# Will this change to a Trainium2 kernel pass its check?

The kernel runs 3 model parts in a row (opt350, modernb, gemma1b) on the 8 cores of one Trainium2 chip. It is written with Tile and Bass and kept as a source tree under src/, which a build step joins into one file. The check builds it, runs it in the instruction-level simulator with the race detector on, and compares the outputs with a reference. The source before the change passes.

## The change

~~~diff
--- a/src/common/ahead.py
+++ b/src/common/ahead.py
@@ -4,8 +4,7 @@
     duo = duo or cx.ring.take(pe)[1]
     rhs = cx.ones[:].unsqueeze(1).to_broadcast([128, 4, 128])
     for _ in range(n):
-        last = pe.eng.matmul(duo[:, 0:512], lhsT=cx.ones[:], rhs=rhs, start=True, stop=True)
-    return pe.tick(last)
+        pe.eng.matmul(duo[:, 0:512], lhsT=cx.ones[:], rhs=rhs, start=True, stop=True)
 def load_table(cx, function):
     act = cx.act
     act.see(cx.marks["ones"])
--- a/src/common/lanes.py
+++ b/src/common/lanes.py
@@ -10,6 +10,8 @@
         return (self.sem, self.n)
     def last(self):
         return (self.sem, self.n)
+    def here(self):
+        return self.tick(self.eng.wait_ge(*self.last()))
     def see(self, *marks):
         for mark in marks:
             if isinstance(mark, list):
--- a/src/common/section.py
+++ b/src/common/section.py
@@ -15,8 +15,11 @@
     def free(self, marks, *tensors):
         self.closer.see(*marks)
         self.close(tensors)
+def gate(cx, name):
+    with section(cx, name):
+        return cx.pool.here()
 @contextmanager
-def section(cx, name, closer=None):
+def section(cx, name, closer=None, by_lanes=()):
     nc, closer = cx.nc, closer or cx.pool
     cx.in_order()
     before = {i.name for i in nc.all_instructions()}
@@ -30,7 +33,8 @@
         seen = names_in(i for i in nc.all_instructions() if i.name not in before)
         early = {ap.tensor.name for aps in state.done.values() for ap in aps}
         late = [t for t in cx.mem.tensors() if t.name in seen - early]
-        state.set(entered, [t for t in late if cx.mem.private(t)])
-        state.close([t for t in late if not cx.mem.private(t)])
+        private = {t.name for t in late if cx.mem.private(t)} | {t.name for t in by_lanes}
+        state.set(entered, [t for t in late if t.name in private])
+        state.close([t for t in late if t.name not in private])
     cx.in_order()
 
--- a/src/gemma1b/cache.py
+++ b/src/gemma1b/cache.py
@@ -1,27 +1,25 @@
 from src.common.consts import OUT, ROW, columns
 from src.common.rings import as_bf16
 from src.gemma1b.config import BLK, OWN
-def turn_keys(cx, t, s, ready):
-    pe, act, dve, ring = cx.pe, cx.act, cx.dve, cx.ring
-    pe.see(*ready)
-    marks = []
-    for f in (0, 1):
-        for g in (0, 16):
-            r, duo = ring.take(pe)
-            ends = []
-            for half, lane in ((0, act), (1, dve)):
-                blocks = range(g + 8 * half, min(g + 8 * half + 8, BLK))
-                if not blocks:
-                    continue
-                bank = as_bf16(duo)[:, half * 1024:half * 1024 + 128 * len(blocks)]
-                for i, b in enumerate(blocks):
-                    last = pe.eng.transpose(bank[:, i * 128:(i + 1) * 128], t.kst[:, b, f * 128:(f + 1) * 128], cx.ident[:])
-                lane.see(pe.tick(last))
-                out = t.kT[:, s, f, blocks[0]:blocks[-1] + 1, :].rearrange("p b c -> p (b c)")
-                ends.append(lane.tick(lane.eng.copy(out, bank) if lane is act else lane.eng.tensor_copy(out, bank)))
-            ring.give(r, *ends)
-            marks += ends
-    return marks
+TURNS = [(s, f, b) for s in range(OWN) for f in (0, 1) for b in range(BLK)]
+def turn_keys(cx, t, *lanes):
+    pe, ring = cx.pe, cx.ring
+    out = t.kT[:].rearrange("p s f b c -> p (s f b c)")
+    r, duo = ring.take(pe)
+    ends = []
+    for half, lane in enumerate(lanes):
+        lo = t.turned_keys
+        blocks = TURNS[lo:lo + 8]
+        t.turned_keys += len(blocks)
+        bank = as_bf16(duo)[:, half * 1024:half * 1024 + 128 * len(blocks)]
+        for i, (s, f, b) in enumerate(blocks):
+            pe.see(t.staged[s])
+            last = pe.eng.transpose(bank[:, i * 128:(i + 1) * 128], t.kst[s][:, b, f * 128:(f + 1) * 128], cx.ident[:])
+        lane.see(pe.tick(last))
+        cut = out[:, lo * 128:(lo + len(blocks)) * 128]
+        ends.append(lane.tick(lane.eng.copy(cut, bank) if lane is cx.act else lane.eng.tensor_copy(cut, bank)))
+    ring.give(r, *ends)
+    t.keys_turned += ends
 def clear_new(cx, t):
     pool = cx.pool
     pool.do(pool.eng.memset(t.knew[:], 0.0))
@@ -32,14 +30,12 @@
     pool = cx.pool
     for s in range(OWN):
         pool.do(pool.eng.memset(t.v[:, s, BLK, :], 0.0))
-def clear_pads(cx, t):
+def clear_pads(cx, t, ready):
     pool = cx.pool
-    pool.do(pool.eng.memset(t.wgate[:, :, 864:896], 0.0))
+    pool.see(*ready)
+    pool.tick(pool.eng.memset(t.wgate[:, :, 864:896], 0.0))
     pool.do(pool.eng.memset(t.wup[:, :, 864:896], 0.0))
-    return pool.last()
-def clear_down(cx, t):
-    pool = cx.pool
-    return pool.do(pool.eng.memset(t.wdown[96:128, 6, :], 0.0))
+    t.padded = pool.tick(pool.eng.memset(t.wdown[96:128, 6, :], 0.0))
 def gains(cx, t):
     dve = cx.dve
     at = ROW["gemma1b_g_a"][0]
--- a/src/gemma1b/layer.py
+++ b/src/gemma1b/layer.py
@@ -1,5 +1,5 @@
 from concourse import mybir
-from src.common.section import section
+from src.common.section import gate, section
 from src.common.stream import LIGHT
 from src.common.ahead import load_table
 from src.gemma1b import attention as att
@@ -12,29 +12,31 @@
 from src.modernb import plan as modernb_plan
 Exp = mybir.ActivationFunctionType.Exp
 Gelu = mybir.ActivationFunctionType.Gelu_apprx_tanh
+def keys(cx, g, t, after):
+    g.staged = [cx.stream.load(*plan.cache(cx, "k", s, g.kst[s][:]), after=[*after, t.east_free, t.wo_free]) for s in (0, 1)]
+def turn_waiting(cx, g):
+    for _ in range(2):
+        cache.turn_keys(cx, g, cx.act, cx.dve)
+def turn_norming(cx, g):
+    for lanes in ((cx.act, cx.act), (cx.act, cx.act), (cx.act,)):
+        cache.turn_keys(cx, g, *lanes)
 def key_weights(cx, g, t):
-    g.w.update(cx.stream.run(plan.projections(cx, g, ("wk", "wv")), after=[t.up_free]))
-def first_weights(cx, g, t):
-    with section(cx, "gemma1b_projections"):
+    with section(cx, "gemma1b_key_weights"):
+        g.w.update(cx.stream.run(plan.projections(cx, g, ("wk", "wv")), after=[cx.pool.here(), t.up_free]))
+def query_weights(cx, g, t):
+    with section(cx, "gemma1b_query_weights"):
         g.w.update(cx.stream.run(plan.projections(cx, g, ("wq",)), after=[t.down_free]))
-        g.k0 = cx.stream.load(*plan.cache(cx, "k", 0, g.kst[:]), after=[t.east_free])
-def turn_first(cx, g, t):
-    with section(cx, "gemma1b_keys0", cx.sp):
-        g.keys_turned = cache.turn_keys(cx, g, 0, [g.k0])
 def attention_weights(cx, g, m):
     with section(cx, "gemma1b_loads"):
+        m.w.update(cx.stream.run(modernb_plan.loads(cx, m, 3), after=[cx.pool.here()]))
         cache.clear_values(cx, g)
-        cache.clear_new(cx, g)
-        g.k1 = cx.stream.load(*plan.cache(cx, "k", 1, g.kst[:]), after=[*g.keys_turned, *m.kv_free])
-        m.w.update(cx.stream.run(modernb_plan.loads(cx, m, 3)))
-        g.values = [cx.stream.load(*plan.cache(cx, "v", s, g.v[:, s, 0:17, :])) for s in (0, 1)]
-        g.w["wo"] = cx.stream.load(*plan.rows(cx, "w_o", g.wo[:]), after=[m.heads_free])
-        cache.gains(cx, g)
-def turn_second(cx, g):
-    with section(cx, "gemma1b_keys1"):
-        cache.clear_pads(cx, g)
-        cache.clear_down(cx, g)
-        g.keys_turned += cache.turn_keys(cx, g, 1, [g.k1])
+        g.values = [cx.stream.load(*plan.cache(cx, "v", s, g.v[:, s, 0:17, :]), after=g.keys_turned) for s in (0, 1)]
+        g.w["wo"] = cx.stream.load(*plan.rows(cx, "w_o", g.wo[:]), after=[m.kv_used])
+def small(cx, g):
+    cache.clear_new(cx, g)
+    cache.gains(cx, g)
+def pads(cx, g, m):
+    cache.clear_pads(cx, g, [m.up_free, m.heads_free])
 def attention(cx, g, m):
     with section(cx, "gemma1b_attention"):
         load_table(cx, Exp)
@@ -42,8 +44,8 @@
         h = enter(cx, g, duo)
         cx.ring.give(r, h)
         cx.stream.limit, cx.stream.size = LIGHT
-        g.w.update(cx.stream.run(plan.mlp_in(cx, g), after=[m.up_free, g.tokens_in]))
-        g.w.update(cx.stream.run(plan.mlp_out(cx, g)))
+        g.w.update(cx.stream.run(plan.mlp_in(cx, g), after=[m.up_free, g.rows_sent]))
+        g.w.update(cx.stream.run(plan.mlp_out(cx, g), after=[m.q_used, m.heads_free]))
         q, v = heads(cx, g, *qkv(cx, g, g.w, [h]))
         r, duo, full = att.scores(cx, g, [q, *g.keys_turned])
         shifted = att.peak(cx, g, duo, full)
--- a/src/gemma1b/mlp.py
+++ b/src/gemma1b/mlp.py
@@ -17,7 +17,7 @@
     return dve.tick(dve.eng.tensor_tensor(out, t.hg[:], wide, ALU.mult))
 def gate_up(cx, t, w, ready):
     pe, act, dve, ring = cx.pe, cx.act, cx.dve, cx.ring
-    pe.see(*ready)
+    pe.see(t.padded, *ready)
     r, duo = ring.take(pe)
     full = []
     for b, name in ((0, "wgate"), (1, "wup")):
--- a/src/gemma1b/plan.py
+++ b/src/gemma1b/plan.py
@@ -4,17 +4,17 @@
 SMALL = 4608
 def place(cx):
     m = cx.mem
-    t = SimpleNamespace(w={})
+    t = SimpleNamespace(w={}, turned_keys=0, keys_turned=[])
     t.kT = m.place("g_kT", "east", 0, [128, OWN, 2, BLK, 128])
-    t.kst = m.place("g_kst", "east", 17408, [128, BLK, E])
+    t.kst = [m.place(f"g_kst{s}", "eastmid", 17408 + 8704 * s, [128, BLK, E]) for s in range(OWN)]
     t.v = m.place("g_v", "eastmid", 26112, [128, OWN, BLK + 1, E])
     t.wgate = m.place("g_wgate", "down", 0, [128, KT, HT * 128])
     t.wup = m.place("g_wup", "down", 16128, [128, KT, HT * 128])
     t.wk = m.place("g_wk", "up", 0, [128, KT, E])
     t.wv = m.place("g_wv", "up", 4608, [128, KT, E])
     t.wq = m.place("g_wq", "up", 9216, [128, KT, 1024])
-    t.wo = m.place("g_wo", "west", 14336, [128, 8, D])
-    t.wdown = m.place("g_wdown", "west", 32768, [128, HT, D])
+    t.wo = m.place("g_wo", "west", 0, [128, 8, D])
+    t.wdown = m.place("g_wdown", "west", 18432, [128, HT, D])
     at = SMALL
     def small(name, shape, dtype=F32):
         nonlocal at
--- a/src/modernb/layer.py
+++ b/src/modernb/layer.py
@@ -17,7 +17,7 @@
 def constants(cx, m, first):
     with section(cx, "modernb_constants", cx.sp):
         first()
-        cx.read_pids(cx.act)
+        cx.read_pids(cx.sp)
         r, duo = cx.ring.take(cx.pe)
         cx.ring.give(r, bands.finish(cx, m, m.edge, m.built, m.tables, duo))
         cx.marks["vcols"] = turn_vectors(cx, cx.later_vec, cx.side.take(cx.pe), N_FIRST, N_ROWS)
@@ -33,19 +33,18 @@
         mark = enter(cx, m, y0, ready, duo)
         cx.ring.give(r, mark, m.xT_mark)
         meanwhile()
-        qkv.keys_values(cx, m, m.w, [mark], [])
+        m.kv_used = qkv.keys_values(cx, m, m.w, [mark], [])
 def queries(cx, m):
-    with section(cx, "modernb_queries", cx.sp):
-        cx.read_pids(cx.sp)
+    with section(cx, "modernb_queries"):
         m.q_mark = qkv.queries(cx, m, m.w)
 def windows(cx, m, acc):
-    with section(cx, "modernb_windows", cx.sp):
+    with section(cx, "modernb_windows"):
         m.pad = cx.pool.tick(cx.pool.eng.memset(m.pT[:, 1152:1216], 0.0))
         m.opened = scores.open_scores(cx, m, [])
         open_sum(cx, m, acc, [])
         m.kv_free = [window.cut(cx, cx.dve, m, 0, 6), window.cut(cx, cx.act, m, 6, 6)]
 def attention(cx, m, acc):
-    with section(cx, "modernb_attention") as body:
+    with section(cx, "modernb_attention"):
         scores.close_scores(cx, m, m.opened, [m.kv_free[0], m.q_mark])
         scores.lower(cx, m)
         v = window.values(cx, m, [m.kv_free[1]])
@@ -56,12 +55,12 @@
         mixT = mix(cx, m, [*p, *v, m.pad])
         m.heads_free = add_heads(cx, m, m.w, acc, [mixT])
         m.h2_mark = second_norm(cx, m, acc, m.heads_free)
-        body.free([m.heads_free], m.wo)
-def feed(cx, m, acc):
-    with section(cx, "modernb_mlp") as body:
+def feed(cx, m, acc, first, meanwhile):
+    with section(cx, "modernb_mlp"):
+        first()
         hid = mlp.gate_up(cx, m, m.w, [m.h2_mark])
         m.up_free = cx.pe.last()
-        body.free([m.up_free], m.wgate, m.wup)
+        meanwhile()
         mlp.down(cx, m, m.w, acc, hid)
 def out(cx, m, acc):
     with section(cx, "modernb_out"):
--- a/src/modernb/qkv.py
+++ b/src/modernb/qkv.py
@@ -27,7 +27,8 @@
     pe.see(w["wv"])
     standing(cx, duo2, t.wv, t.hT, 4, OWN)
     read, turned = turn_by_position(cx, t, t.mine[:, 0:KT, :], t.kb, t.k1, t.k2, duo[:, 0:N], duo[:, 512:512 + N], k, tables)
-    act.see(standing(cx, duo2[:, 4 * OWN:], t.wv, t.hT, 2, OWN, first=4))
+    used = standing(cx, duo2[:, 4 * OWN:], t.wv, t.hT, 2, OWN, first=4)
+    act.see(used)
     copied = act.tick(act.eng.copy(t.mine[:, KT:2 * KT, :], duo2[:, 0:N].rearrange("p (j c) -> p j c", j=KT)))
     ring.give(r, read)
     ring.give(s, copied)
@@ -36,11 +37,13 @@
         copy = lane.eng.copy if lane is act else lane.eng.tensor_copy
         lane.tick(copy(t.first[:, tiles, :], t.mine[:, tiles, 0:EDGE]))
         lane.tick(copy(t.last[:, tiles, :], t.mine[:, tiles, OWN - EDGE:OWN]))
+    return used
 def queries(cx, t, w):
     ring, pe = cx.ring, cx.pe
     r, duo = ring.take(pe)
     q = project(cx, t.wq, t.hT, duo[:, 0:N], [w["wq"]])
     read, turned = turn_by_position(cx, t, t.qT[:], t.qb, t.q1, t.q2, duo[:, 0:N], duo[:, 512:512 + N], q, [])
     ring.give(r, read)
+    t.q_used = q
     return turned
 
--- a/src/opt350/ffn.py
+++ b/src/opt350/ffn.py
@@ -42,7 +42,8 @@
         for m in range(HT):
             if n == 0:
                 pe.see(ready[m], w[f"wdown{m // 4}"])
-            pe.eng.matmul(acc[0:OWN, cut], lhsT=t.hidT[:, m, 0:OWN], rhs=t.wdown[:, m, cut], start=False, stop=False)
+            last = pe.eng.matmul(acc[0:OWN, cut], lhsT=t.hidT[:, m, 0:OWN], rhs=t.wdown[:, m, cut], start=False, stop=False)
+    return pe.tick(last)
 def down_turned(cx, t, w, h, ready):
     pe, act, dve, ring = cx.pe, cx.act, cx.dve, cx.ring
     for g in (0, 2):
--- a/src/opt350/layer.py
+++ b/src/opt350/layer.py
@@ -32,37 +32,37 @@
     open_projection(cx, t, t.w, t.open[1])
 def project(cx, t, loads):
     with section(cx, "opt350_project"):
+        loads(cx.pool.here())
         r, acc = t.open
         marks = out_projection(cx, t, t.w, acc)
-        loads()
+        t.wo_free = marks[-1]
         warm(cx, 6, cx.side.take(cx.pe))
         s, duo = cx.ring.take(cx.pe)
         t.x1 = first_norm(cx, t, acc, marks, duo)
         cx.ring.give(r, t.scaled[0], t.scaled[1])
         cx.ring.give(s, *t.x1)
 def up_own(cx, t):
-    with section(cx, "opt350_up_own", cx.sp):
+    with section(cx, "opt350_up_own", cx.sp, by_lanes=[t.hidT]):
         cx.pe.see(*t.x1)
         t.hid_own = hidden(cx, t, t.w, t.x1T[:], 0, 1, [])
 def peers(cx, t, loads):
-    with section(cx, "opt350_peers") as body:
+    with section(cx, "opt350_peers", by_lanes=[t.hidT, t.wdown]):
+        loads(cx.pool.here())
         t.hid_peers = hidden(cx, t, t.w, t.x1P[:].rearrange("p d j c -> p j d c"), 1, 3, [])
         t.up_free = cx.pe.last()
         down_turned(cx, t, t.w, 0, t.hid_peers)
-        loads()
-        body.free([t.up_free], t.wup)
 def peers_rest(cx, t):
-    with section(cx, "opt350_peers_rest"):
+    with section(cx, "opt350_peers_rest", by_lanes=[t.hidT, t.wdown]):
         down_turned(cx, t, t.w, 1, t.hid_peers)
-def down_own(cx, t):
+def down_own(cx, t, waiting, norming):
     acc = cx.duos[3]
-    with section(cx, "opt350_down_own") as body:
+    with section(cx, "opt350_down_own", by_lanes=[t.hidT, t.wdown, t.y0]):
         own_base(cx, t, acc, t.w)
-        down(cx, t, t.w, acc, t.hid_own)
+        t.down_free = down(cx, t, t.w, acc, t.hid_own)
+        waiting()
         marks = add_peers(cx, t, acc)
-        t.down_free = cx.pe.last()
-        body.free([t.down_free], t.wdown)
-        warm(cx, 24)
+        norming()
+        warm(cx, 12)
         second_norm(cx, t, acc, marks)
 def rest(cx, t):
     norm_rest(cx, t)
--- a/src/schedule.py
+++ b/src/schedule.py
@@ -3,20 +3,21 @@
 from src.common.consts import build_consts32, place_consts
 from src.common.core import Core
 from src.common.rings import Side
-from src.common.section import section
+from src.common.section import gate, section
 from src.gemma1b import layer as gemma
 from src.gemma1b import plan as gemma_plan
 from src.modernb import layer as modernb
 from src.modernb import plan as modernb_plan
 from src.opt350 import layer as opt
 from src.opt350 import plan as opt_plan
-def store(cx, out, own, slots, rows, lo, hi):
-    nc = cx.nc
+def slots(tile, rows):
+    return [tile[rows * (r // 4):rows * (r // 4) + rows, r % 4, :] for r in range(7)]
+def store(cx, out, own, tile, rows, lo, hi):
+    nc, n = cx.nc, hi - lo
     nc.sync.dma_start(out=out[lo:hi, :], in_=own[lo:hi, :])
     theirs = out[rows:8 * rows, :].rearrange("(r p) f -> p r f", p=rows)[lo:hi]
-    nc.sync.dma_start(out=theirs, in_=slots[lo:hi], cond=cx.sp.pid == 0)
-def to_zero_rows(cx, slots, src, lo, hi, long=False):
-    return exchange.to_zero(cx, [slots[lo:hi, r, :] for r in range(7)], src[lo:hi, :], long=long)
+    for at, first, ranks in ((0, 0, 4), (n, 4, 3)):
+        nc.sync.dma_start(out=theirs[:, first:first + ranks], in_=tile[at:at + n, 0:ranks, :], cond=cx.sp.pid == 0)
 def run(tc, ins, outs):
     nc = tc.nc
     cx = Core(tc, ins, outs)
@@ -24,8 +25,8 @@
     cx.stat = cx.mem.place("stat", "const", 7168, [128, 64], F32)
     place_consts(cx)
     t, m, g = opt_plan.place(cx), modernb_plan.place(cx), gemma_plan.place(cx)
-    y0_in = cx.mem.place("y0_in", "west", 0, [96, 7, 1024])
-    y1_in = cx.mem.place("y1_in", "west", 0, [48, 7, 768])
+    y0_in = cx.mem.place("y0_in", "eastmid", 17408, [96, 4, 1024])
+    y1_in = cx.mem.place("y1_in", "west", 36864, [96, 4, 768])
     cx.mem.expose(y0_in, y1_in)
     acc = cx.duos[3]
     flat = lambda x: x[:, :, :].rearrange("p a c -> p (a c)")
@@ -38,43 +39,43 @@
     tokens = [[flat(t.x1P[:, d, 4 * h:4 * h + 4, :]) for d in range(3)] for h in (0, 1)]
     with exchange.four(cx, tokens[0] + tokens[1]) as peers:
         modernb.constants(cx, m, lambda: opt.open_project(cx, t))
-        opt.project(cx, t, lambda: modernb.weights(cx, m, 1, [t.heads_in]))
+        opt.project(cx, t, lambda sent: modernb.weights(cx, m, 1, [sent]))
         for h in (0, 1):
             peers.send(tokens[h], [flat(t.x1T[:, 4 * h:4 * h + 4, :])] * 3, h == 1)
     with exchange.four(cx, [flat(x) for half in t.part_in for x in half]) as peers:
         opt.up_own(cx, t)
-        opt.peers(cx, t, lambda: (modernb.weights(cx, m, 2, [t.started]), gemma.key_weights(cx, g, t)))
+        opt.peers(cx, t, lambda sent: (gemma.keys(cx, g, t, [sent]), modernb.weights(cx, m, 2, [])))
         peers.send([flat(x) for x in t.part_in[0]], [flat(x) for x in t.part_out[0]], False)
         opt.peers_rest(cx, t)
         peers.send([flat(x) for x in t.part_in[1]], [flat(x) for x in t.part_out[1]], True)
+        gemma.key_weights(cx, g, t)
         modernb.slots(cx, m)
     pieces = lambda x: [flat(x[:, 6 * h:6 * h + 6, :]) for h in (0, 1)]
     links = {-2: ([flat(m.kv[0])], [flat(m.last)]), -1: (pieces(m.kv[1]), pieces(m.mine)),
              1: (pieces(m.kv[2]), pieces(m.mine)), 2: ([flat(m.kv[3])], [flat(m.first)])}
     with exchange.neighbours(cx, links):
-        opt.down_own(cx, t)
-        gemma.first_weights(cx, g, t)
+        opt.down_own(cx, t, lambda: gemma.turn_waiting(cx, g), lambda: gemma.turn_norming(cx, g))
+        gemma.query_weights(cx, g, t)
         modernb.keys(cx, m, t.y0, t.y0_marks, lambda: opt.rest(cx, t))
-    with to_zero_rows(cx, y0_in, t.y0, 0, 48):
+    gemma.attention_weights(cx, g, m)
+    with exchange.to_zero(cx, slots(y0_in, 48), t.y0[0:48, :]):
         modernb.queries(cx, m)
-        gemma.turn_first(cx, g, t)
         modernb.windows(cx, m, acc)
     modernb.attention(cx, m, acc)
-    gemma.attention_weights(cx, g, m)
     store(cx, outs[0], t.y0, y0_in, 96, 0, 48)
     with exchange.alltoall(cx, g.rows[:], m.rows[:], "R (S t) c -> S (R t) c"):
-        modernb.feed(cx, m, acc)
-    with to_zero_rows(cx, y1_in, m.y1, 0, 48):
+        modernb.feed(cx, m, acc, lambda: gemma.small(cx, g), lambda: gemma.pads(cx, g, m))
+    g.rows_sent = gate(cx, "gemma1b_rows_sent")
+    with exchange.to_zero(cx, slots(y1_in, 48), m.y1[:]):
         modernb.out(cx, m, acc)
-        gemma.turn_second(cx, g)
     x2 = g.x2[:].rearrange("p j c -> p (j c)")
     with exchange.gather(cx, g.x2all[:].rearrange("p r j c -> p r (j c)"), x2, "R p c -> S p R c"):
         gemma.attention(cx, g, m)
     store(cx, outs[1], m.y1, y1_in, 48, 0, 48)
+    with exchange.to_zero(cx, slots(y0_in, 48), t.y0[48:96, :], long=True):
+        pass
     with exchange.to_zero(cx, [g.parts[:, r, :] for r in range(7)], g.part_out[:]):
         gemma.feed(cx, g)
-    with to_zero_rows(cx, y0_in, t.y0, 48, 96, long=True):
-        pass
     store(cx, outs[0], t.y0, y0_in, 96, 48, 96)
     gemma.last(cx, g)
     nc.sync.dma_start(out=outs[2][:, :], in_=g.y2[:])
~~~

## Review

The change moves tiles in the east, eastmid and west regions and replaces several waits with semaphore marks. This listing is to show which files make up src/ and so where memory, sections, exchanges and lanes are defined.

~~~text
$ wc -l src/*
     1 src/NAME
   206 src/build.py
    12 src/common/ahead.py
    40 src/common/arena.py
    45 src/common/colnorm.py
    68 src/common/consts.py
    28 src/common/core.py
    95 src/common/exchange.py
    25 src/common/lanes.py
    10 src/common/matmul.py
    31 src/common/norm.py
    21 src/common/rings.py
    35 src/common/section.py
    36 src/common/stream.py
    16 src/common/turn.py
    63 src/gemma1b/attention.py
    48 src/gemma1b/cache.py
    14 src/gemma1b/config.py
    30 src/gemma1b/enter.py
    37 src/gemma1b/finish.py
    45 src/gemma1b/heads.py
    63 src/gemma1b/layer.py
    39 src/gemma1b/mlp.py
    84 src/gemma1b/plan.py
    21 src/gemma1b/project.py
    26 src/gemma1b/rms.py
     8 src/main.py
    53 src/modernb/bands.py
    13 src/modernb/config.py
    24 src/modernb/enter.py
    68 src/modernb/layer.py
    30 src/modernb/mix.py
    64 src/modernb/mlp.py
    65 src/modernb/plan.py
    39 src/modernb/probs.py
    15 src/modernb/project.py
    45 src/modernb/qkv.py
    51 src/modernb/scores.py
    25 src/modernb/window.py
    54 src/opt350/attention.py
    21 src/opt350/causal.py
    18 src/opt350/config.py
    81 src/opt350/ffn.py
    68 src/opt350/layer.py
    32 src/opt350/mix.py
    70 src/opt350/plan.py
    30 src/opt350/probs.py
    45 src/opt350/project.py
    49 src/opt350/qkv.py
    48 src/opt350/scores.py
    14 src/opt350/second_norm.py
    80 src/schedule.py
  2249 total
~~~

The listing names src/common/section.py and src/common/arena.py, likely the section and memory helpers. What does the section helper open, set and close, and in which order does it wait?

~~~text
$ cat -n src/common/section.py | sed -n '1,35p'
1	from contextlib import contextmanager
2	def names_in(instructions):
3	    aps = [getattr(a, "bass_ap", None) for i in instructions for a in (*i.ins, *i.outs)]
4	    return {ap.tensor.name for ap in aps if ap is not None}
5	class Open:
6	    def __init__(self, cx, closer):
7	        self.cx, self.closer, self.done, self.count = cx, closer, {}, 0
8	    def close(self, tensors):
9	        self.closer.eng.wait_ge(*self.closer.last()).then_inc(self.cx.fin, 1)
10	        self.count += 1
11	        return self.set(self.count, tensors)
12	    def set(self, count, tensors):
13	        self.done[(self.cx.fin, count)] = [t[:] for t in tensors]
14	        return count
15	    def free(self, marks, *tensors):
16	        self.closer.see(*marks)
17	        self.close(tensors)
18	@contextmanager
19	def section(cx, name, closer=None):
20	    nc, closer = cx.nc, closer or cx.pool
21	    cx.in_order()
22	    before = {i.name for i in nc.all_instructions()}
23	    state = Open(cx, closer)
24	    with cx.tc.tile_critical(name=name, done=state.done):
25	        entered = state.close([])
26	        yield state
27	        for lane in cx.lanes:
28	            if lane is not closer and lane.n:
29	                closer.see(lane.last())
30	        seen = names_in(i for i in nc.all_instructions() if i.name not in before)
31	        early = {ap.tensor.name for aps in state.done.values() for ap in aps}
32	        late = [t for t in cx.mem.tensors() if t.name in seen - early]
33	        state.set(entered, [t for t in late if cx.mem.private(t)])
34	        state.close([t for t in late if not cx.mem.private(t)])
35	    cx.in_order()
~~~

The listing shows src/common/arena.py at 40 lines. How are the named regions laid out in bytes, and what makes a tensor private or exposed?

~~~text
$ cat -n src/common/arena.py | sed -n '1,40p'
1	from concourse import mybir
2	BF = mybir.dt.bfloat16
3	F32 = mybir.dt.float32
4	SIZE = {BF: 2, F32: 4}
5	K = 1024
6	BASE = 16896
7	SPANS = {
8	    "const": (BASE, 10 * K),
9	    "east": (BASE + 10 * K, 30 * K),
10	    "mid": (BASE + 40 * K, 16 * K),
11	    "eastmid": (BASE + 10 * K, 46 * K),
12	    "up": (BASE + 56 * K, 32 * K),
13	    "down": (BASE + 88 * K, 32 * K),
14	    "west": (BASE + 120 * K, 51 * K),
15	    "act": (BASE + 171 * K, 36 * K),
16	}
17	class Arena:
18	    def __init__(self, nc):
19	        self.nc = nc
20	        self.placed, self.bytes, self.exposed = {}, {}, []
21	        self.duos = [nc.alloc_psum_tensor(f"duo{i}", [128, 1024], F32) for i in range(4)]
22	    def place(self, name, span, at, shape, dtype=BF):
23	        first, room = SPANS[span]
24	        size = SIZE[dtype]
25	        for n in shape[1:]:
26	            size *= n
27	        assert at % 32 == 0 and at + size <= room, (name, at, size, room)
28	        t = self.nc.alloc_sbuf_tensor_at(name, list(shape), dtype, offset=first + at)
29	        self.placed[name] = t
30	        self.bytes[t.name] = (first + at, first + at + size)
31	        return t
32	    def expose(self, *tensors):
33	        self.exposed += [self.bytes[t.name] for t in tensors]
34	    def private(self, t):
35	        if t.name not in self.bytes:
36	            return True
37	        lo, hi = self.bytes[t.name]
38	        return all(hi <= a or b <= lo for a, b in self.exposed)
39	    def tensors(self):
40	        return [*self.placed.values(), *self.duos]
~~~

The arena is shown: east is 30 KiB from BASE+10 KiB, eastmid covers east and mid, and private means no overlap with an exposed span. A section opens with one fin increment and closes with another. The old schedule puts y0_in and y1_in at west 0; the change moves y0_in to eastmid 17408 and y1_in to west 36864. Which opt350 tiles lie in east, mid and west, and until which byte?

~~~text
$ cat -n src/opt350/plan.py | sed -n '1,70p'
1	from types import SimpleNamespace
2	from concourse import bass
3	from src.common.arena import BF, F32, K
4	from src.opt350.config import BLK, D, HT, KT, OWN, TOK
5	def place(cx):
6	    m = cx.mem
7	    t = SimpleNamespace()
8	    t.x = m.place("o_x", "east", 0, [128, BLK, D])
9	    t.xT = m.place("o_xT", "east", 12 * K, [128, KT, TOK])
10	    t.wq = m.place("o_wq", "east", 24 * K, [128, KT, 128])
11	    t.wk = m.place("o_wk", "east", 26 * K, [128, KT, 128])
12	    t.wv = m.place("o_wv", "east", 28 * K, [128, KT, 128])
13	    t.wo = m.place("o_wo", "mid", 0, [128, KT, D])
14	    t.wup = m.place("o_wup", "up", 0, [128, KT, 128 * HT])
15	    t.wdown = m.place("o_wdown", "up", 16 * K, [128, HT, D])
16	    t.qT = m.place("o_qT", "act", 0, [128, TOK])
17	    t.kT = m.place("o_kT", "act", 1536, [128, TOK])
18	    t.v = m.place("o_v", "act", 3072, [128, BLK, 2, 65])
19	    t.pT = m.place("o_pT", "act", 4672, [128, 2, 2688])
20	    t.peak = m.place("o_peak", "act", 15424, [128, 16], F32)
21	    t.shift = m.place("o_shift", "act", 15488, [128, BLK, 128])
22	    t.aug = m.place("o_aug", "act", 17024, [128, TOK])
23	    t.mix = m.place("o_mix", "act", 18560, [128, BLK, 2, 64])
24	    t.rsum = m.place("o_rsum", "act", 20096, [128, BLK, 2], F32)
25	    t.mixT = m.place("o_mixT", "act", 20160, [128, TOK])
26	    t.mask_s = m.place("o_mask_s", "act", 28 * K, [128, 2, 128])
27	    t.mask_t = m.place("o_mask_t", "act", 28 * K + 512, [128, 2, 128])
28	    t.pick = m.place("o_pick", "act", 29 * K, [128, 2, 128])
29	    t.gm = m.place("o_gm", "const", 3072, [OWN + 1, 2, D])
30	    t.heads = m.place("o_heads", "act", 21696, [128, KT, OWN])
31	    t.xown = m.place("o_xown", "act", 23232, [OWN, D])
32	    t.xn = m.place("o_xn", "act", 0, [OWN, D])
33	    t.x1T = m.place("o_x1T", "act", 2 * K, [128, KT, OWN])
34	    t.x1P = m.place("o_x1P", "act", 3584, [128, 3, KT, OWN])
35	    t.hidT = m.place("o_hidT", "act", 8448, [128, HT, 4 * OWN])
36	    t.y0 = m.place("o_y0", "up", 28 * K, [OWN, D])
37	    t.part_out = [[m.place(f"o_part_out{h}{d}", "act", 17408 + 768 * (3 * h + d), [128, 4, OWN]) for d in range(3)]
38	                  for h in (0, 1)]
39	    t.part_in = [[m.place(f"o_part_in{h}{d}", "act", 23552 + 768 * (3 * h + d), [128, 4, OWN]) for d in range(3)]
40	                 for h in (0, 1)]
41	    t.tmp = m.place("o_tmp", "act", 3584, [OWN, D], F32)
42	    m.expose(t.mixT, t.heads, t.x1T, t.x1P, t.y0, *t.part_out[0], *t.part_out[1], *t.part_in[0], *t.part_in[1])
43	    return t
44	def qkv_loads(cx, t):
45	    ins = cx.ins
46	    x = {f"x{b}": (t.x[:, b, :], ins["opt350_x"][b * 128:(b + 1) * 128, :]) for b in range(BLK)}
47	    w = {n: (getattr(t, n)[:], ins[f"opt350_w_{n[1]}"][:, :].rearrange("(p j) n -> p j n", j=KT)) for n in ("wq", "wk", "wv")}
48	    return {"x0": x["x0"], "x1": x["x1"], **w, **x}
49	def small_loads(cx, t):
50	    ins = cx.ins
51	    wide = lambda name: ins[name][:].unsqueeze(0).to_broadcast([OWN, D])
52	    return {
53	        "rows0": (t.gm[OWN:OWN + 1, 0, :], ins["opt350_b_o"][:].unsqueeze(0)),
54	        "rows1": (t.gm[OWN:OWN + 1, 1, :], ins["opt350_b_down"][:].unsqueeze(0)),
55	        "gm0": (t.gm[0:OWN, 0, :], wide("opt350_g_m")),
56	        "gm1": (t.gm[0:OWN, 1, :], wide("opt350_b_m")),
57	    }
58	def load_own(cx, t):
59	    cx.read_pids(cx.pool)
60	    src = cx.ins["opt350_x"][bass.ds(cx.pool.pid * OWN, OWN), :]
61	    cx.pool.eng.dma_start(out=t.xown[:], in_=src).then_inc(cx.own_sem, 16)
62	    return (cx.own_sem, 16)
63	def out_load(cx, t):
64	    return {"wo": (t.wo[:], cx.ins["opt350_w_o"][:, :].rearrange("(j p) n -> p j n", p=128))}
65	def up_loads(cx, t, lo, hi):
66	    w = cx.ins["opt350_w_up"][:, :].rearrange("(j p) n -> p j n", p=128)
67	    return {f"wup{c}": (t.wup[:, :, c * 512:(c + 1) * 512], w[:, :, c * 512:(c + 1) * 512]) for c in range(lo, hi)}
68	def down_loads(cx, t):
69	    w = cx.ins["opt350_w_down"][:, :].rearrange("(j p) n -> p j n", p=128)
70	    return {f"wdown{c}": (t.wdown[:, c * 4:(c + 1) * 4, :], w[:, c * 4:(c + 1) * 4, :]) for c in range(2)}
~~~

Which modernb tiles lie in east, mid, up, down and west, and which weights does each load group fetch?

~~~text
$ cat -n src/modernb/plan.py | sed -n '1,65p'
1	from types import SimpleNamespace
2	from src.common.arena import F32
3	from src.modernb.config import D, EDGE, FF, HALF, HT, KT, OWN, WIN
4	def place(cx):
5	    m = cx.mem
6	    t = SimpleNamespace(w={})
7	    t.wk = m.place("m_wk", "west", 0, [128, KT, D])
8	    t.wv = m.place("m_wv", "west", 9216, [128, KT, D])
9	    t.wq = m.place("m_wq", "west", 18432, [128, KT, D])
10	    t.wo = m.place("m_wo", "west", 27648, [128, KT, D])
11	    t.wdown = m.place("m_wdown", "west", 36864, [128, HT, D])
12	    t.wgate = m.place("m_wgate", "down", 0, [128, KT, FF])
13	    t.wup = m.place("m_wup", "down", 13824, [128, KT, FF])
14	    t.mask = m.place("m_mask", "const", 7488, [128, WIN])
15	    t.maskT = m.place("m_maskT", "const", 7840, [HALF, 2, OWN])
16	    t.sel = m.place("m_sel", "const", 8032, [12, KT, HALF])
17	    t.cosT = m.place("m_cosT", "const", 9088, [128, OWN], F32)
18	    t.sinT = m.place("m_sinT", "const", 9280, [128, OWN], F32)
19	    t.rot = m.place("m_rot", "const", 9472, [128, 128])
20	    t.sign = m.place("m_sign", "const", 9728, [128, 1], F32)
21	    t.kv = [m.place(f"m_kv{i}", "act", 17408 + 1280 * i, [128, 2 * KT, (EDGE, OWN, OWN, EDGE)[i]]) for i in range(4)]
22	    t.first = m.place("m_first", "act", 15360, [128, 2 * KT, EDGE])
23	    t.last = m.place("m_last", "act", 15872, [128, 2 * KT, EDGE])
24	    t.h = m.place("m_h", "act", 0, [96, D])
25	    t.hT = m.place("m_hT", "act", 1536, [128, KT, OWN])
26	    t.kb = m.place("m_kb", "act", 2112, [128, KT, OWN])
27	    t.k1 = m.place("m_k1", "act", 2688, [128, KT, OWN], F32)
28	    t.k2 = m.place("m_k2", "act", 3840, [128, KT, OWN], F32)
29	    t.qb = m.place("m_qb", "act", 4992, [128, KT, OWN])
30	    t.q1 = m.place("m_q1", "act", 5568, [128, KT, OWN], F32)
31	    t.q2 = m.place("m_q2", "act", 6720, [128, KT, OWN], F32)
32	    t.mine = m.place("m_mine", "act", 7936, [128, 2 * KT, OWN])
33	    t.qT = m.place("m_qT", "act", 9088, [128, KT, OWN])
34	    t.win = m.place("m_win", "act", 9728, [128, 2 * KT, WIN])
35	    t.turns = m.place("m_turns", "act", 35 * 1024, [OWN, 2, 4, 32])
36	    t.v = m.place("m_v", "act", 31 * 1024, [HALF, 2, 12, 65])
37	    t.pT = m.place("m_pT", "act", 22528, [HALF, 12 * 96 + 64])
38	    t.mix = m.place("m_mix", "act", 24960, [128, KT, 64])
39	    t.mixT = m.place("m_mixT", "act", 25728, [128, KT, OWN])
40	    t.neg = m.place("m_neg", "act", 14080, [128, KT], F32)
41	    t.shift = m.place("m_shift", "act", 14112, [128, KT, 2])
42	    t.aug = m.place("m_aug", "act", 14144, [12, 128])
43	    t.rsum = m.place("m_rsum", "act", 14080, [128, KT], F32)
44	    t.xT = m.place("m_xT", "act", 26752, [128, KT, OWN])
45	    t.c = m.place("m_c", "act", 25216, [128, KT, OWN], F32)
46	    t.cg = m.place("m_cg", "act", 3840, [128, KT, OWN], F32)
47	    t.vb = m.place("m_vb", "act", 2112, [128, KT, OWN])
48	    t.sqb = m.place("m_sqb", "act", 2688, [128, KT, OWN])
49	    t.ms = m.place("m_ms", "act", 27328, [OWN, 1], F32)
50	    t.rstd = m.place("m_rstd", "act", 27360, [OWN, 1], F32)
51	    t.diag = m.place("m_diag", "act", 27392, [OWN, OWN], F32)
52	    t.h2T = m.place("m_h2T", "act", 28576, [128, KT, OWN])
53	    t.gelu = m.place("m_gelu", "act", 27712, [128, HT, OWN])
54	    t.hidT = m.place("m_hidT", "act", 0, [128, HT, OWN])
55	    t.y1 = m.place("m_y1", "act", 1024, [OWN, D])
56	    t.y1T = m.place("m_y1T", "act", 2560, [128, KT, 16])
57	    t.rows = m.place("m_rows", "act", 29728, [16, D])
58	    t.yT = m.place("m_yT", "act", 29152, [128, KT, OWN])
59	    m.expose(*t.kv, t.first, t.last, t.mine, t.rows, t.y1)
60	    return t
61	def rows(cx, t, names):
62	    return {n: (getattr(t, n)[:], cx.ins[f"modernb_w_{n[1:]}"][:, :].rearrange("(j p) n -> p j n", p=128)) for n in names}
63	BATCHES = (("wk",), ("wv", "wq"), ("wo", "wgate", "wup"), ("wdown",))
64	def loads(cx, t, batch):
65	    return rows(cx, t, BATCHES[batch])
~~~

The diff shows kst split in two tiles at eastmid 17408 and 26112, the second starting at the same offset as v at eastmid 26112. Which other gemma1b tiles are placed?

~~~text
$ cat -n src/gemma1b/plan.py | sed -n '1,80p'
1	from types import SimpleNamespace
2	from src.common.arena import F32
3	from src.gemma1b.config import BLK, D, E, HID, HT, KT, OWN, TOK
4	SMALL = 4608
5	def place(cx):
6	    m = cx.mem
7	    t = SimpleNamespace(w={})
8	    t.kT = m.place("g_kT", "east", 0, [128, OWN, 2, BLK, 128])
9	    t.kst = m.place("g_kst", "east", 17408, [128, BLK, E])
10	    t.v = m.place("g_v", "eastmid", 26112, [128, OWN, BLK + 1, E])
11	    t.wgate = m.place("g_wgate", "down", 0, [128, KT, HT * 128])
12	    t.wup = m.place("g_wup", "down", 16128, [128, KT, HT * 128])
13	    t.wk = m.place("g_wk", "up", 0, [128, KT, E])
14	    t.wv = m.place("g_wv", "up", 4608, [128, KT, E])
15	    t.wq = m.place("g_wq", "up", 9216, [128, KT, 1024])
16	    t.wo = m.place("g_wo", "west", 14336, [128, 8, D])
17	    t.wdown = m.place("g_wdown", "west", 32768, [128, HT, D])
18	    at = SMALL
19	    def small(name, shape, dtype=F32):
20	        nonlocal at
21	        size = (4 if dtype is F32 else 2)
22	        for n in shape[1:]:
23	            size *= n
24	        out = m.place(f"g_{name}", "act", at, shape, dtype)
25	        at += -(-size // 32) * 32
26	        return out
27	    bf = cx.ones.dtype
28	    t.rows = small("rows", [16, 768], bf)
29	    t.gain = small("gain", [128, 4, KT])
30	    t.gqk = small("gqk", [128, 5, 2])
31	    t.tail = small("tail", [1, 128], bf)
32	    t.x = small("x", [128, KT, OWN])
33	    t.xg1 = small("xg1", [128, KT, OWN])
34	    t.sq = small("sq", [128, KT, OWN])
35	    t.part = small("part", [128, TOK])
36	    t.part2 = small("part2", [128, OWN], bf)
37	    t.ms2 = small("ms2", [128, OWN])
38	    t.rstd2 = small("rstd2", [128, OWN])
39	    t.ms = small("ms", [TOK, 1])
40	    t.rstd = small("rstd", [TOK, 1])
41	    t.diag = small("diag", [TOK, TOK])
42	    t.hT = small("hT", [128, KT, OWN], bf)
43	    t.qk = small("qk", [128, 5, 2, OWN])
44	    t.qksq = small("qksq", [128, 5, 2, OWN])
45	    t.turn = small("turn", [128, 5, 2, OWN])
46	    t.turned = small("turned", [128, 5, 2, OWN])
47	    t.qT = small("qT", [128, 2, OWN, 4], bf)
48	    t.knew = small("knew", [128, 2, OWN, 128], bf)
49	    t.vT = small("vT", [128, 2, OWN], bf)
50	    t.peak = small("peak", [128, 8])
51	    t.top = small("top", [8, 1])
52	    t.tops = small("tops", [8, OWN, BLK + 1, 4])
53	    t.pT = small("pT", [128, OWN, BLK + 1, 4], bf)
54	    t.sums = small("sums", [128, 8])
55	    t.rsum = small("rsum", [128, 8])
56	    t.mixT = small("mixT", [128, 8, OWN], bf)
57	    t.y = small("y", [128, KT, OWN])
58	    t.x2 = small("x2", [128, KT, OWN])
59	    t.x2all = small("x2all", [128, 8, KT, OWN])
60	    t.sq2 = small("sq2", [128, 8, KT, OWN])
61	    t.hg = small("hg", [128, 8, KT, OWN])
62	    t.h2T = small("h2T", [128, KT, TOK], bf)
63	    t.gelu = small("gelu", [128, HT * TOK], bf)
64	    t.hidT = small("hidT", [128, HT, TOK], bf)
65	    t.part_out = small("part_out", [128, KT * TOK], bf)
66	    t.parts = small("parts", [128, 7, KT * TOK], bf)
67	    t.total = small("total", [128, KT, TOK])
68	    t.y2T = small("y2T", [128, KT, TOK], bf)
69	    t.y2 = small("y2", [TOK, D], bf)
70	    assert at <= 26176, at
71	    m.expose(t.rows, t.x2, t.x2all, t.part_out, t.parts, t.y2)
72	    return t
73	def cache(cx, name, s, tile):
74	    return (tile, cx.ins[f"gemma1b_{name}_past"][s, 0, :, :].rearrange("(p b) e -> p b e", b=BLK))
75	def rows(cx, name, tile):
76	    return (tile, cx.ins[f"gemma1b_{name}"][:, :].rearrange("(j p) n -> p j n", p=128))
77	def projections(cx, t, names):
78	    return {n: rows(cx, f"w_{n[1:]}", getattr(t, n)[:]) for n in names}
79	def mlp_in(cx, t):
80	    return {n: rows(cx, f"w_{n[1:]}", getattr(t, n)[:, :, 0:HID]) for n in ("wgate", "wup")}
~~~

The plan lines and the diff give the placements in east, eastmid, mid, up, down and west: o_wdown and o_y0 share up, o_wo lies at mid, and g_kst1 with g_v lie across east and mid. On which engine does to_zero send, what does it wait for, and does it care about the partitions of a slot?

~~~text
$ cat -n src/common/exchange.py | sed -n '75,95p'
75	@contextmanager
76	def to_zero(cx, slots, src, long=False):
77	    with cx.tc.collective(replica_groups=CHIP, shared_outs=slots, sems=2, alternate_barrier_sems=True,
78	                          stream="long" if long else None) as cc:
79	        yield
80	        cx.in_order()
81	        here, read = cc.sems[0], None if long else cc.sems[1]
82	        for arm in cx.tc.SwitchCoreId(POOL, n=512):
83	            rank = arm.logical % 8
84	            if rank:
85	                to, mask = rank_on_chip(arm, 0)
86	                assert mask & TO_ZERO == TO_ZERO
87	                top_up(cc, arm, here, read, 7)
88	                cc.remote_dma(slots[rank - 1], src, remote_sem=here, pid=to.pnc, routing_id=to.rid, dma_engine_mask=TO_ZERO,
89	                              local_sem=read)
90	                if not long:
91	                    cc.wait_inc(read, 8 * TO_ZERO.bit_count(), acquire_for_writing=[src], block_collective=True)
92	            else:
93	                cc.wait_entry_barrier(synchronizes=slots)
94	        cc.wait_inc(here, 7 * TO_ZERO.bit_count(), acquire=slots)
95	    cx.in_order()
~~~

The lines showed to_zero sending from Pool, with stream long only where long=True is passed. For r 4 to 6 the new slots lie at partitions 48 to 95, also where the source is partitions 0 to 47. The diff lists y0 at the entered value in opt350_down_own. Which calls write o_y0 in the second norm and in rest, and after which marks?

~~~text
$ cat -n src/opt350/second_norm.py | sed -n '1,14p'
1	from src.common.norm import Stats, affine_rows, row_stats
2	from src.opt350.config import EPS, OWN
3	def second_norm(cx, t, acc, marks):
4	    st = Stats(cx.stat, OWN, 2)
5	    halves = [acc[0:OWN, 0:512], acc[0:OWN, 512:1024]]
6	    rstd, _ = row_stats(cx, st, list(zip(halves, marks)), EPS)
7	    t.norm = (st, acc, rstd)
8	    t.y0_marks = [features(cx, t, 0, 512), features(cx, t, 512, 768)]
9	def features(cx, t, lo, hi):
10	    st, acc, rstd = t.norm
11	    gain, bias = t.gm[0:OWN, 0, lo:hi], t.gm[0:OWN, 1, lo:hi]
12	    return affine_rows(cx, t.y0[:, lo:hi], t.tmp[:, lo:hi], acc[0:OWN, lo:hi], st, gain, bias, [rstd])
13	def rest(cx, t):
14	    return features(cx, t, 768, 1024)
~~~

The opt350 layer takes wo_free from the last mark of out_projection. Which PE matmul carries that mark?

~~~text
$ cat -n src/opt350/project.py | sed -n '1,45p'
1	from src.common.consts import column
2	from src.common.norm import Stats, row_stats, scale_rows
3	from src.common.turn import affine_out, turn_rows
4	from src.opt350.config import EPS, KT, OWN
5	def add_row(cx, t, acc, i, ready):
6	    pe = cx.pe
7	    pe.see(*ready)
8	    for n in (0, 1):
9	        cut = slice(n * 512, (n + 1) * 512)
10	        pe.eng.matmul(acc[0:OWN, cut], lhsT=cx.ones[OWN:OWN + 1, 0:OWN], rhs=t.gm[OWN:OWN + 1, i, cut], start=True, stop=False)
11	def open_projection(cx, t, w, acc):
12	    pe = cx.pe
13	    add_row(cx, t, acc, 0, [w["rows0"], cx.marks["ones"]])
14	    pe.see(w["xown"])
15	    for n in (0, 1):
16	        cut = slice(n * 512, (n + 1) * 512)
17	        pe.eng.matmul(acc[0:OWN, cut], lhsT=cx.ident[0:OWN, 0:OWN], rhs=t.xown[:, cut], start=False, stop=False)
18	def out_projection(cx, t, w, acc):
19	    pe = cx.pe
20	    pe.see(w["wo"])
21	    marks = []
22	    for n in (0, 1):
23	        cut = slice(n * 512, (n + 1) * 512)
24	        for s in range(KT):
25	            last = pe.eng.matmul(acc[0:OWN, cut], lhsT=t.heads[:, s, :], rhs=t.wo[:, s, cut], start=False, stop=s == KT - 1)
26	            if n == s == 0:
27	                t.heads_in = pe.tick(last)
28	        marks.append(pe.tick(last))
29	    return marks
30	def first_norm(cx, t, acc, marks, duo):
31	    st = Stats(cx.stat, OWN, 2)
32	    halves = [acc[0:OWN, 0:512], acc[0:OWN, 512:1024]]
33	    rstd, off = row_stats(cx, st, list(zip(halves, marks)), EPS)
34	    a = scale_rows(cx.act, cx, t.xn[:, 0:512], halves[0], st, [off])
35	    b = scale_rows(cx.dve, cx, t.xn[:, 512:1024], halves[1], st, [rstd])
36	    out, t.scaled = [], (a, b)
37	    for lane, first, n, at in ((cx.dve, 0, 5, 0), (cx.act, 5, 3, 512)):
38	        bank = duo[:, at:at + n * OWN]
39	        full = turn_rows(cx, bank, lambda j: t.xn[:, (first + j) * 128:(first + j + 1) * 128], n, OWN,
40	                         cx.ident[0:OWN, 0:OWN], [a, b])
41	        lane.see(full)
42	        for j in range(n):
43	            gain, bias = column(cx, "opt350_g_a", first + j), column(cx, "opt350_b_a", first + j)
44	            out.append(affine_out(lane, cx, t.x1T[:, first + j, :], bank[:, j * OWN:(j + 1) * OWN], gain, bias))
45	    return out
~~~

The change waits on m.kv_used and m.q_used for m_wk, m_wv and m_wq. What does project return in the modernb qkv code, and which calls lie behind these marks?

~~~text
$ cat -n src/modernb/qkv.py | sed -n '1,45p'
1	from concourse import mybir
2	from src.common.matmul import standing
3	from src.modernb.config import EDGE, KT, OWN
4	ALU = mybir.AluOpType
5	N = KT * OWN
6	def project(cx, w, hT, bank, ready):
7	    cx.pe.see(*ready)
8	    return standing(cx, bank, w, hT, KT, OWN)
9	def turn_by_position(cx, t, out, raw, a, b, bank, rot_bank, full, ready):
10	    pe, act, dve = cx.pe, cx.act, cx.dve
11	    act.see(full)
12	    rounded = act.tick(act.eng.copy(raw[:].rearrange("p j c -> p (j c)"), bank))
13	    pe.see(rounded)
14	    swapped = pe.tick(pe.eng.matmul(rot_bank, lhsT=t.rot[:], rhs=raw[:].rearrange("p j c -> p (j c)"), start=True, stop=True))
15	    wide = lambda table: table[:].unsqueeze(1).to_broadcast([128, KT, OWN])
16	    shape = lambda x: x.rearrange("p (j c) -> p j c", j=KT)
17	    dve.see(rounded, *ready)
18	    dve.tick(dve.eng.tensor_tensor(a[:], shape(bank), wide(t.cosT), ALU.mult))
19	    dve.see(swapped)
20	    both = dve.do(dve.eng.tensor_tensor(b[:], shape(rot_bank), wide(t.sinT), ALU.mult))
21	    return both, dve.tick(dve.eng.tensor_tensor(out, a[:], b[:], ALU.add))
22	def keys_values(cx, t, w, ready, tables):
23	    ring, pe, act = cx.ring, cx.pe, cx.act
24	    r, duo = ring.take(pe)
25	    k = project(cx, t.wk, t.hT, duo[:, 0:N], [w["wk"], *ready])
26	    s, duo2 = ring.take(pe)
27	    pe.see(w["wv"])
28	    standing(cx, duo2, t.wv, t.hT, 4, OWN)
29	    read, turned = turn_by_position(cx, t, t.mine[:, 0:KT, :], t.kb, t.k1, t.k2, duo[:, 0:N], duo[:, 512:512 + N], k, tables)
30	    act.see(standing(cx, duo2[:, 4 * OWN:], t.wv, t.hT, 2, OWN, first=4))
31	    copied = act.tick(act.eng.copy(t.mine[:, KT:2 * KT, :], duo2[:, 0:N].rearrange("p (j c) -> p j c", j=KT)))
32	    ring.give(r, read)
33	    ring.give(s, copied)
34	    for lane, mark, tiles in ((cx.dve, turned, slice(0, KT)), (act, copied, slice(KT, 2 * KT))):
35	        lane.see(mark)
36	        copy = lane.eng.copy if lane is act else lane.eng.tensor_copy
37	        lane.tick(copy(t.first[:, tiles, :], t.mine[:, tiles, 0:EDGE]))
38	        lane.tick(copy(t.last[:, tiles, :], t.mine[:, tiles, OWN - EDGE:OWN]))
39	def queries(cx, t, w):
40	    ring, pe = cx.ring, cx.pe
41	    r, duo = ring.take(pe)
42	    q = project(cx, t.wq, t.hT, duo[:, 0:N], [w["wq"]])
43	    read, turned = turn_by_position(cx, t, t.qT[:], t.qb, t.q1, t.q2, duo[:, 0:N], duo[:, 512:512 + N], q, [])
44	    ring.give(r, read)
45	    return turned
~~~

With o_y0 now listed at the entered value of opt350_down_own, the closing wait of that section no longer covers it. Which lanes read y0 in modernb/enter.py, and do they wait for y0_marks?

~~~text
$ cat -n src/modernb/enter.py | sed -n '1,24p'
1	from concourse import mybir
2	from src.common.consts import columns
3	from src.common.norm import Stats, row_stats
4	from src.common.turn import turn_rows
5	from src.modernb.config import D, EPS, KT, OWN
6	ALU = mybir.AluOpType
7	def gained(cx, lane, out, bank, name):
8	    gain = columns(cx, name).unsqueeze(2).to_broadcast([128, KT, OWN])
9	    return lane.tick(lane.eng.tensor_tensor(out, bank.rearrange("p (j c) -> p j c", j=KT), gain, ALU.mult))
10	def enter(cx, t, y0, ready, duo):
11	    act, dve = cx.act, cx.dve
12	    st = Stats(cx.stat, 96, 2, at=16)
13	    parts = [(y0[:, 0:384], ready[0]), (y0[:, 384:D], ready[1])]
14	    rstd, _ = row_stats(cx, st, parts, EPS)
15	    dve.see(rstd)
16	    mark = dve.tick(dve.eng.tensor_scalar(t.h[:], y0[:, 0:D], st.mean, st.rstd, op0=ALU.subtract, op1=ALU.mult))
17	    bank = duo[:, 0:KT * OWN]
18	    full = turn_rows(cx, bank, lambda j: t.h[:, j * 128:(j + 1) * 128], KT, OWN, cx.odd[:], [mark])
19	    dve.see(full)
20	    mark = gained(cx, dve, t.hT[:], bank, "modernb_g_a")
21	    full = turn_rows(cx, duo[:, 512:512 + KT * OWN], lambda j: y0[:, j * 128:(j + 1) * 128], KT, OWN, cx.odd[:], [])
22	    act.see(full)
23	    t.xT_mark = act.tick(act.eng.copy(t.xT[:].rearrange("p j c -> p (j c)"), duo[:, 512:512 + KT * OWN]))
24	    return mark
~~~

The second norm lines showed that y0_marks come from affine_rows over columns 0 to 512 and 512 to 768. Which lane writes y0 there, and does the returned mark lie behind that write?

~~~text
$ cat -n src/common/norm.py | sed -n '1,31p'
1	from concourse import mybir
2	ALU = mybir.AluOpType
3	Identity = mybir.ActivationFunctionType.Identity
4	class Stats:
5	    def __init__(self, tile, rows, chunks, at=0):
6	        s = tile[0:rows, at:at + 6 * chunks + 4]
7	        self.words = s[:, 0:6 * chunks]
8	        self.word = [s[:, 6 * c:6 * c + 6] for c in range(chunks)]
9	        self.rows, m = rows, 6 * chunks
10	        self.pair, self.mean, self.var = s[:, m:m + 2], s[:, m:m + 1], s[:, m + 1:m + 2]
11	        self.rstd, self.off = s[:, m + 2:m + 3], s[:, m + 3:m + 4]
12	def row_stats(cx, st, parts, eps):
13	    dve, pool = cx.dve, cx.pool
14	    for c, (src, mark) in enumerate(parts):
15	        dve.see(mark)
16	        dve.tick(dve.eng.bn_stats(st.word[c], src))
17	    dve.see(dve.last())
18	    dve.do(dve.eng.bn_aggr(st.pair, st.words))
19	    pool.see(dve.tick(dve.eng.tensor_scalar_add(st.var, st.var, eps)))
20	    rstd = pool.do(pool.eng.tensor_tensor(st.rstd, st.var, cx.mhalf[0:st.rows, 0:1], ALU.pow))
21	    return rstd, pool.tick(pool.eng.tensor_scalar(st.off, st.mean, st.rstd, -1.0, op0=ALU.mult, op1=ALU.mult))
22	def scale_rows(lane, cx, out, src, st, ready):
23	    lane.see(*ready)
24	    if lane is cx.act:
25	        return lane.tick(lane.eng.activation(out, src, Identity, bias=st.off, scale=st.rstd))
26	    return lane.tick(lane.eng.tensor_scalar(out, src, st.mean, st.rstd, op0=ALU.subtract, op1=ALU.mult))
27	def affine_rows(cx, out, tmp, src, st, gain, bias, ready):
28	    dve = cx.dve
29	    dve.see(*ready)
30	    dve.do(dve.eng.scalar_tensor_tensor(tmp, src, st.mean, gain, op0=ALU.subtract, op1=ALU.mult))
31	    return dve.tick(dve.eng.scalar_tensor_tensor(out, tmp, st.rstd, bias, op0=ALU.mult, op1=ALU.add))
~~~

The lines of enter.py and norm.py showed DVE writing o_y0 and modernb's DVE waiting for both y0_marks. The open question for the run is whether the kernel passes with the new placements and waits.

## Verdict

1. The change loads and turns keys earlier, moves y0_in, y1_in, g_wo and g_wdown, and replaces frees and section-end waits by lane marks.
2. g_kst1 (eastmid 26112 to 34816) overlaps the end of o_wq, o_wk, o_wv and the first part of o_wo. Its load waits for pool.here in opt350_peers, after Pool closed opt350_project, and for wo_free. The g_v load waits for keys_turned, which follow the transposes.
3. y0_in (17408 to 25600) overlaps g_kst0, which is therefore exposed and closes at the end of opt350_down_own. Both y0 receives use the same bytes; the store between them stands outside any section.
4. g_wo (west 0 to 18432) waits for kv_used; g_wdown (18432 to 34560) for q_used and heads_free; y1_in (36864 to 43008) meets m_wdown alone, exposed and closed. The pads wait for up_free and heads_free, and PE waits for padded.
5. With by_lanes, y0 loses its close in opt350_down_own; enter.py lines 13 and 14 and norm.py line 15 wait for y0_marks. g_wq waits for down_free.
6. Turns: nine lane entries, eight with eight blocks and the last with four, cover 68.
7. The long send now precedes the parts exchange; it names no local_sem. Open: the rule for shifted partitions, likely harmless. This weighs most; a pass is likely.

Forecast: passes.

## The check

~~~text
tile_stack_opt350_modernb_gemma1b.py: 50 modules, 2101 lines
Relative error of output 0 in the simulator: 3.932e-03
Relative error of output 1 in the simulator: 6.187e-03
Relative error of output 2 in the simulator: 8.921e-03
1 passed
~~~

## What the pass rests on

The check passed with relative errors 3.932e-03, 6.187e-03 and 8.921e-03, so the change holds as it stands. Which message does the check print when the g_wq load in gemma1b_query_weights no longer waits for t.down_free, a wait that the source before the change has too?

g_wq lies at up 9216 to 27648 and o_wdown at up 16384 to 32768. by_lanes lists o_wdown at the entered value of opt350_down_own, which Pool signals without waiting for the PE matmuls of down. The pool.here in gemma1b_key_weights lies before that section, so it covers none of them. t.down_free, the tick on the last of these matmuls, orders the load. Without it the load on SP can overwrite o_wdown while PE reads it, and the race detector should report the pair.

~~~diff
--- a/src/gemma1b/layer.py
+++ b/src/gemma1b/layer.py
@@ -25,7 +25,7 @@
         g.w.update(cx.stream.run(plan.projections(cx, g, ("wk", "wv")), after=[cx.pool.here(), t.up_free]))
 def query_weights(cx, g, t):
     with section(cx, "gemma1b_query_weights"):
-        g.w.update(cx.stream.run(plan.projections(cx, g, ("wq",)), after=[t.down_free]))
+        g.w.update(cx.stream.run(plan.projections(cx, g, ("wq",)), after=[]))
 def attention_weights(cx, g, m):
     with section(cx, "gemma1b_loads"):
         m.w.update(cx.stream.run(modernb_plan.loads(cx, m, 3), after=[cx.pool.here()]))
~~~

The build should go through, and the run likely stops with a RaceCondition between a DMA write of g_wq and a PE matmul's read of o_wdown in opt350_down_own.

~~~text
tile_stack_opt350_modernb_gemma1b.py: 50 modules, 2101 lines
E   concourse.bass_interp.WorkerRaceCondition: Worker process crashed during simulation: 1 (exit code 1), 2 (exit code 1), 3 (exit code 1), 4 (exit code 1), 5 (exit code 1), 6 (exit code 1), 7 (exit code 1), 8 (exit code 1)
E   Worker 1 raised bass_rust.RaceCondition: Single-core race (core 0)
E   WRITE(timed_kernel/g_wq_209) without proper synchronization with prior op READ(timed_kernel/o_wdown_111) which is PE instruction #573, but this WRITE is only synchronized with PE instructions through #562. The current op is SDMA packets on HWDGE queue of SP (qSPDynamicHW) engines 0,1,2,3,4,5,6,7,8,9,10,11,12,13,14,15 (#53 on engine 0).
E   Prior Instruction I-3498 :  PE Matmult out=[dt.float32@duo3_set:[[1024, 96], [1, 512]]] in=[dt.bfloat16@timed_kernel/o_wdown_111_set:[[8192, 128], [1, 512]], dt.bfloat16@timed_kernel/o_hidT_131_set:[[3072, 128], [1, 96]]] start_tensor_calc=False stop_tensor_calc=False tile_size=(128, 128) tile_position=(0, 0)  layer=timed_kernel
E   Current Instruction I-3684 :  SP DMACopy out=[dt.bfloat16@timed_kernel/g_wq_209_set+3072:[[9216, 128], [1024, 3], [1, 1024]]] in=[dt.bfloat16@gemma1b_w_q_set+393216:[[1024, 128], [131072, 3], [1, 1024]]] queue=qSPDynamicHW mode=Copy oob_is_err=True cce_op=AluOpType.bypass single_packet=False ant_dge_precooked=True  update:S[stream11]+=16 layer=timed_kernel
E   Prior READ AP: PhysicalAccessPattern(ap=[[8192, 128], [1, 512]], offset=0, dtype=dt.bfloat16, dynamic_ap_info=None, memref='timed_kernel/o_wdown_111', memsetref='timed_kernel/o_wdown_111_set', shape_register=None, bass_ap=None)
E   Current WRITE AP: PhysicalAccessPattern(ap=[[9216, 128], [1024, 3], [1, 1024]], offset=3072, dtype=dt.bfloat16, dynamic_ap_info=None, memref='timed_kernel/g_wq_209', memsetref='timed_kernel/g_wq_209_set', shape_register=None, bass_ap=None)
E   Shadow view of prior READ:876
E   Shadow view of current WRITE:1008
E   Prior Instruction Traceback:
E     File "test_sim_stack_opt350_modernb_gemma1b.py", line 1161, in test_tile_stack_opt350_modernb_gemma1b
E       _rtest()
E     File "test_sim_stack_opt350_modernb_gemma1b.py", line 867, in test_tile_stack_opt350_modernb_gemma1b
E       _ret = tile_stack_opt350_modernb_gemma1b_kernel(tc, ins, outs)
E     File "src/main.py:8, in tile_stack_opt350_modernb_gemma1b_kernel
E       schedule__run(tc, ins, outs)
E     File "src/schedule.py:57, in schedule__run
E       opt350_layer__down_own(cx, t, lambda: gemma1b_layer__turn_waiting(cx, g), lambda: gemma1b_layer__turn_norming(cx, g))
E     File "src/opt350/layer.py:61, in opt350_layer__down_own
E       t.down_free = opt350_ffn__down(cx, t, t.w, acc, t.hid_own)
E     File "src/opt350/ffn.py:45, in opt350_ffn__down
E       last = pe.eng.matmul(acc[0:opt350_config__OWN, cut], lhsT=t.hidT[:, m, 0:opt350_config__OWN], rhs=t.wdown[:, m, cut], start=False, stop=False)
E   Current Instruction Traceback:
E     File "test_sim_stack_opt350_modernb_gemma1b.py", line 1161, in test_tile_stack_opt350_modernb_gemma1b
E       _rtest()
E     File "test_sim_stack_opt350_modernb_gemma1b.py", line 867, in test_tile_stack_opt350_modernb_gemma1b
E       _ret = tile_stack_opt350_modernb_gemma1b_kernel(tc, ins, outs)
E     File "src/main.py:8, in tile_stack_opt350_modernb_gemma1b_kernel
E       schedule__run(tc, ins, outs)
E     File "src/schedule.py:58, in schedule__run
E       gemma1b_layer__query_weights(cx, g, t)
E     File "src/gemma1b/layer.py:28, in gemma1b_layer__query_weights
E       g.w.update(cx.stream.run(gemma1b_plan__projections(cx, g, ("wq",)), after=[]))
E     File "src/common/stream.py:36, in run
E       return {name: self.load(dst, src, after) for name, (dst, src) in loads.items()}
E     File "src/common/stream.py:22, in load
E       marks.append(self.piece(*piece, size // parts))
E     File "src/common/stream.py:30, in piece
E       self.lane.eng.dma_start(out=dst, in_=src).then_inc(sem, 16)
E   caused by RuntimeError: in instruction I-3684: OpDebugInfo(OpDebugInfoData { op_name: None, tensorizer_id: None, filename: Some("tile_stack_opt350_modernb_gemma1b.py"), lineno: Some(241), bass_funcname: Some("common_stream__Stream.piece"), kernel_name: Some("test_tile_stack_opt350_modernb_gemma1b:timed_kernel"), 
E   (The other workers' errors are in this exception's `raised`, and on stderr.)
1 failed
~~~

## Why

In src/gemma1b/layer.py, query_weights loads g_wq into up bytes 9216 to 27648, over o_wdown at 16384 to 32768. The change drops body.free for o_wdown, and by_lanes lists that tile at the entered value of opt350_down_own. The load still waits for t.down_free, now the PE tick on the last matmul of down in src/opt350/ffn.py, and the check passed. With that wait alone removed, the run stopped with a RaceCondition on core 0: the g_wq write was synchronized with PE only through #562, while the o_wdown read was #573. The runs do not isolate the change's other moves and waits.

In these runs, the g_wq load over o_wdown held where SP waited for a PE tick behind down's matmuls, and raced where that wait was gone.

Read before the verdict: src/common/section.py:1-35, src/common/arena.py:1-40, src/opt350/plan.py:1-70, src/modernb/plan.py:1-65, src/gemma1b/plan.py:1-80, src/common/exchange.py:75-95, src/opt350/second_norm.py:1-14, src/opt350/project.py:1-45, src/modernb/qkv.py:1-45, src/modernb/enter.py:1-24, src/common/norm.py:1-31.
